# Will this change to a Trainium2 kernel pass its check?

The kernel runs 3 model parts in a row (dcn, ernie, nllbd) on the 8 cores of one Trainium2 chip. It is written with Tile and Bass and kept as a source tree under src/, which a build step joins into one file. The check builds it, runs it in the instruction-level simulator with the race detector on, and compares the outputs with a reference. The source before the change passes.

## The change

~~~diff
--- a/src/schedule.py
+++ b/src/schedule.py
@@ -1,5 +1,4 @@
 from contextlib import ExitStack
-from itertools import islice
 from concourse import mybir
 from src.common import consts, norms, warm
 from src.common.arena import Arena
@@ -78,8 +77,8 @@
         steps(rest)
         store(k, 1, k.done2, k.y1, slice(192, 768))
         k.exchange.finish()
-FILL = {"mo": 3, "x1": 2, "pp": 3, "over": 4, "norm a": 2, "m0": 2, "y0": 2, "norm c": 1, "softmax 1": 1}
-FILL |= {"m1": 3, "y1": 2, "norm m": 1, "hid": 3, "y2": 1}
+FILL = {"mo": 3, "x1": 2, "pp": 3, "over": 4, "norm a": 2, "softmax 0": 2, "m0": 3, "y0": 2}
+FILL |= {"norm c": 1, "softmax 1": 1, "m1": 2, "y1": 1, "norm m": 1, "hid": 2, "y2": 1}
 def steps(work, n=None):
     for _ in work if n is None else range(n):
         if n is not None:
@@ -118,13 +117,11 @@
 def other_work(k, part):
     yield from attention.Attention(k, part, [0, 1], [2], [3]).steps()
     yield from oproj.run(k, part, [0, 1])
+    yield from dcn_out.send(k, [0, 1])
     norms.load_tables(k)
     oproj.peer(k, part, 2)
     yield
-    hidden = mlp.up(k, part, [(2, 3), (0, 1)])
-    yield from islice(hidden, 3)
-    yield from dcn_out.send(k, [0, 1])
-    yield from hidden
+    yield from mlp.up(k, part, [(2, 3), (0, 1)])
     yield from mlp.down(k, part, [[0, 1, 2, 3]] * 2)
     ernie_out.turn(k, part, [0, 1])
     k.done2 = ernie_out.send(k, part)
~~~

## Review

The change reorders dcn_out.send ahead of norms.load_tables, oproj.peer and the whole of mlp.up, and re-keys the FILL table. This read asks how src/schedule.py drives other_work through FILL and steps.

~~~text
$ cat -n src/schedule.py | sed -n '1,80p'
1	from contextlib import ExitStack
2	from itertools import islice
3	from concourse import mybir
4	from src.common import consts, norms, warm
5	from src.common.arena import Arena
6	from src.common.exchange import Exchange
7	from src.common.kernel import Kernel
8	from src.common.pipeline import Pipes
9	from src.common.spmd import Core
10	from src.common.stream import CALM, SLOT, Stream
11	from src.dcn import config as dcn_config
12	from src.dcn import cross, deep, load, norm
13	from src.dcn import out as dcn_out
14	from src.dcn import plan as dcn_plan
15	from src.ernie import attention, mlp, oproj, qkv
16	from src.ernie import config as ernie_config
17	from src.ernie import out as ernie_out
18	from src.ernie import plan as ernie_plan
19	from src.ernie import tables as ernie_tables
20	from src.nllbd import config as nllbd_config
21	from src.nllbd import inputs, layer, memory
22	from src.nllbd import plan as nllbd_plan
23	from src.nllbd import tables as nllbd_tables
24	BF16 = mybir.dt.bfloat16
25	ET = mybir.EngineType
26	STAGES = [
27	    *("dcn.load", "dcn.c0", "dcn.d1", "dcn.c1", "dcn.d2", "dcn.d3", "ernie.qkv"),
28	    *("early.attn", "early.mlp", "nllbd.mem", "nllbd.run", "late.attn", "late.mlp"),
29	]
30	BESIDE = {
31	    "late.attn": {"early.attn", "early.mlp", "nllbd.mem", "nllbd.run"},
32	    "late.mlp": {"early.mlp", "nllbd.mem", "nllbd.run"},
33	}
34	RING = 27
35	def buffers():
36	    ring = [("ring", (128, RING * SLOT // 2), BF16, STAGES[0], STAGES[-1])]
37	    fixed = [(n, s, d, STAGES[0], STAGES[-1]) for n, s, d in consts.BUFFERS]
38	    return ring + fixed + dcn_plan.BUFFERS + ernie_plan.BUFFERS + nllbd_plan.BUFFERS
39	def shards():
40	    return dcn_config.shards() | ernie_config.shards() | nllbd_config.shards()
41	def run(tc, ins, outs):
42	    nc = tc.nc
43	    k = Kernel(tc, ins, outs)
44	    with ExitStack() as stack:
45	        k.arena = Arena(tc, STAGES, buffers(), BESIDE)
46	        k.arena.open(stack)
47	        k.y0 = nc.dram_tensor("y0_rank0", [1024, 1024], BF16)
48	        k.y1 = nc.dram_tensor("y1_rank0", [768, 1024], BF16)
49	        landing = dcn_plan.SHARED + ernie_plan.SHARED + nllbd_plan.SHARED
50	        for name in landing:
51	            k.new(name)
52	        shared = [k[n][:] for n in landing] + [k.y0[:, :], k.y1[:, :]]
53	        me, other = Core(nc.sync), Core(nc.scalar)
54	        load.vectors(k, nc.scalar)
55	        load.fetch(k, load.tiles(k), me, nc.sync)
56	        k.pipes = Pipes(tc)
57	        k.stream = Stream(tc, k.arena.sbuf_pool, k.arena.where["ring"], RING, nc.sync)
58	        dcn = dcn_plan.loads(ins, me)
59	        k.stream.follow(dcn[:4])
60	        k.stream.depth = CALM
61	        k.stream.follow(dcn[4:])
62	        consts.build(k)
63	        k.exchange = stack.enter_context(Exchange(tc, sems=48, shared=shared))
64	        norms.load_tables(k)
65	        stages(k, me, other)
66	def stages(k, me, other):
67	    with k.tc.manual_schedule(engines={ET.PE, ET.Activation, ET.DVE, ET.Pool, ET.SP}):
68	        first_layer(k, me, other)
69	        early, late = ernie_config.EARLY, ernie_config.LATE
70	        qkv.own(k)
71	        steps(k.memory)
72	        k.stream.release("nllbd.memory")
73	        qkv.peer(k)
74	        rest = other_work(k, late)
75	        fill = lambda gap: steps(rest, FILL.get(gap, 0))
76	        front(k, early, fill)
77	        layer.run(k, [4, 5, 6, 7], fill, lambda: stored_early(k))
78	        steps(rest)
79	        store(k, 1, k.done2, k.y1, slice(192, 768))
80	        k.exchange.finish()
~~~

The dcn_out.send generator is what the change moves. This read asks which tiles, banks, exchange calls and engines src/dcn/out.py uses and how many steps it yields.

~~~text
$ cat -n src/dcn/out.py | sed -n '1,80p'
1	from concourse import mybir
2	from src.dcn import config as c
3	BF16 = mybir.dt.bfloat16
4	def send(k, banks):
5	    yo, tiles = k["dcn.yo"], []
6	    for i, (n, at, *_) in enumerate(c.row_tiles(0)):
7	        pt = k.arena.bank(banks[i % len(banks)], (128, c.KT, 128), BF16, name="turn")
8	        for m in range(c.KT):
9	            k.nc.tensor.transpose(pt[:n, m, :], yo[:, m, at : at + n], k.ident[:])
10	        t = k.new(f"dcn.out{i}")
11	        k.nc.vector.tensor_copy(t[:].rearrange("n (f m) -> n m f", m=c.KT), pt[:n])
12	        tiles.append(t)
13	        if i < 2:
14	            yield
15	    def pieces(rank):
16	        cols = slice(rank % 2 * c.HALF, (rank % 2 + 1) * c.HALF)
17	        return [
18	            (c.rows_of(k.y0, tile, cols), t[:], share) for t, tile, share in zip(tiles, c.row_tiles(rank // 2), (4, 6, 6))
19	        ]
20	    k.done0 = k.exchange.to_rank0(pieces)
21	    yield
~~~

The fill callback is handed to layer.run. This read asks at which points src/nllbd/layer.py calls fill, and in what order.

~~~text
$ cat -n src/nllbd/layer.py | sed -n '1,80p'
1	from src.common import warm
2	from src.nllbd import attention, inputs, mlp, proj
3	from src.nllbd import config as c
4	def run(k, banks, fill, halfway):
5	    attention.buffers(k)
6	    x0, x1, x2, out = k["nllbd.take"], k.new("nllbd.x1"), k.new("nllbd.x2"), k.new("nllbd.out")
7	    fill("over")
8	    inputs.norm(k, x0, "a", banks[2:4], fill)
9	    attention.own(k, banks, fill)
10	    fill("m0")
11	    proj.output(k, 0, proj.small(k, "o"), k["nllbd.m0"], "b_o", x0, x1, banks[0], fill)
12	    inputs.norm(k, x1, "c", banks[2:4], fill)
13	    attention.cross(k, banks, fill)
14	    fill("m1")
15	    halfway()
16	    proj.output(k, 1, proj.small(k, "co"), k["nllbd.m1"], "b_co", x1, x2, banks[0], fill)
17	    k.stream.release("nllbd.small")
18	    inputs.norm(k, x2, "m", banks[2:4], fill)
19	    hidden = mlp.up(k, banks[0])
20	    fill("hid")
21	    warm.spin(k, banks[2], 30)
22	    proj.output(k, 2, k.stream.get("nllbd.down")[:].rearrange("p r b n -> p (r b) n"), hidden, "b_down", x2, out, banks[1], fill)
23	    k.stream.release("nllbd.down")
24	    rows = k.outs[2].rearrange("(i j) f -> j i f", j=2)
25	    for j in range(2):
26	        k.nc.sync.dma_start(out=rows[j], in_=out[j * c.PART : (j + 1) * c.PART, :])
~~~

The FILL now has a new key softmax 0. This read asks how many steps src/ernie/attention.py yields and what memory and PSUM banks they use.

~~~text
$ cat -n src/ernie/attention.py | sed -n '1,80p'
1	from concourse import mybir
2	from src.common import softmax
3	from src.ernie import config as c
4	F32, BF16 = mybir.dt.float32, mybir.dt.bfloat16
5	def values(k, bank):
6	    pt = k.arena.bank(bank, (128, c.KEY_TILES, c.DIM), BF16, name="turn")
7	    vt = k.new("ernie.vt")
8	    k.nc.scalar.copy(vt[:], k["ernie.kvall"][:, :, 1, :].rearrange("p j (t n) -> p t j n", n=c.KEYS))
9	    for t in range(c.KEY_TILES):
10	        k.nc.tensor.transpose(pt[:, t, :], vt[:, t].rearrange("p j n -> p (j n)"), k.ident[:])
11	    k.nc.vector.tensor_copy(k.new("ernie.v")[:], pt[:])
12	class Attention:
13	    def __init__(self, k, part, scores, turned, mixed):
14	        self.k, self.part = k, part
15	        self.banks = scores, turned, mixed
16	        if part is c.EARLY:
17	            k.new("ernie.st"), k.new("ernie.tops")
18	        self.p, self.pt, self.mo = (k.new(f"{part.name}.{n}") for n in ("p", "pt", "mo"))
19	    def steps(self):
20	        units = list(enumerate(self.part.units))
21	        flight = []
22	        for unit in units + [None, None]:
23	            flight.append((*unit, self.exponents(*unit, self.scores(*unit))) if unit else None)
24	            oldest, middle, _ = ([None, None] + flight)[-3:]
25	            out = self.product(*oldest[:2]) if oldest else None
26	            if middle:
27	                self.flip(*middle)
28	            if oldest:
29	                self.keep(oldest[1], out)
30	            yield
31	        self.k.exchange.swap([(self.k[f"{self.part.name}.mp"][:], self.mo[:])])
32	        yield
33	    def scores(self, turn, s):
34	        k, nc, tiles = self.k, self.k.nc, s // 2 + 1
35	        keys = k["ernie.kvall"][:, :, 0, :].rearrange("p j (t n) -> p t j n", n=c.KEYS)
36	        rows = k["ernie.q"][:, s].rearrange("p h n -> p (h n)")
37	        banks, out = self.banks[0], []
38	        for first in range(0, tiles, 4):
39	            n = min(4, tiles - first)
40	            at = banks[(first // 4 if tiles > 4 else turn) % len(banks)]
41	            ps = k.arena.bank(at, (128, 4, 4, c.KEYS), F32, name="score")
42	            last = first + n == tiles
43	            nc.tensor.matmul(ps[:, :n], lhsT=rows, rhs=keys[:, first : first + n], start=True, stop=not last)
44	            if last:
45	                nc.tensor.matmul(ps[:, n - 1], lhsT=k.ident[:], rhs=k["ernie.mask"][:, s % 2], start=False, stop=True)
46	            out.append(ps[:, :n].rearrange("p t j n -> p (t j n)"))
47	        return out
48	    def exponents(self, turn, s, ps):
49	        p = self.p[:, turn % 3]
50	        out = [p[:, 4 * i : 4 * i + x.shape[1] // 128].rearrange("p t n -> p (t n)") for i, x in enumerate(ps)]
51	        softmax.exponents(self.k, ps, out, self.k["ernie.st"][:, s], self.k["ernie.tops"][:, s], c.SCALE)
52	        return out
53	    def flip(self, turn, s, p):
54	        k, turned, tiles = self.k, self.banks[1], s // 2 + 1
55	        softmax.normalize(k, p, k["ernie.st"][:, s], k["ernie.tops"][:, s])
56	        pt = k.arena.bank(turned[turn % len(turned)], (128, c.KEY_TILES, 128), BF16, name="turn")
57	        for t in range(tiles):
58	            k.nc.tensor.transpose(pt[:, t, :], self.p[:, turn % 3, t, :], k.ident[:])
59	        k.nc.scalar.copy(self.pt[:, turn % 2, :tiles], pt[:, :tiles])
60	    def product(self, turn, s):
61	        k, mixed, tiles = self.k, self.banks[2], s // 2 + 1
62	        out = k.arena.bank(mixed[turn % len(mixed)], (128, 128), F32, name="mix")
63	        for t in range(tiles):
64	            w = self.pt[:, turn % 2, t, :]
65	            k.nc.tensor.matmul(out[:], lhsT=k["ernie.v"][:, t, :], rhs=w, start=t == 0, stop=t == tiles - 1)
66	        return out
67	    def keep(self, s, out):
68	        at = s * c.ROWS - self.part.first
69	        mo = self.mo[:, :, at : at + c.ROWS]
70	        self.k.nc.vector.tensor_copy(mo, out[:].rearrange("p (h n) -> p h n", n=c.ROWS))
~~~

The send now stands directly behind oproj.run. This read asks what src/ernie/oproj.py run and peer use as banks, exchange and yields.

~~~text
$ cat -n src/ernie/oproj.py | sed -n '1,80p'
1	from concourse import mybir
2	from src.common import norms
3	from src.common.matmul import Accumulators, project, strided
4	from src.ernie import config as c
5	ALU = mybir.AluOpType
6	def run(k, part, banks):
7	    nc, name = k.nc, part.name
8	    w = strided(k.stream.get("ernie.o")[:], c.KT)
9	    acc = Accumulators(k, banks, 512 // (c.KT // len(banks)), c.KT, used=part.n)
10	    for half, mixed in enumerate((k[name + ".mo"], k[name + ".mp"])):
11	        for m in range(c.KT):
12	            project(k, acc, [m], [(w, half * c.HEADS, mixed, c.HEADS)], first=half == 0, last=half == 1)
13	            if m == 1 or half == 0 and m == 3:
14	                yield
15	    x, xo = k.new(name + ".x1"), k.new(name + ".x1o")
16	    for m in range(c.KT):
17	        at = slice(64 + part.first, 64 + part.first + part.n)
18	        nc.vector.tensor_tensor(x[:, m, :], acc(m), k["dcn.yo"][:, m, at], op=ALU.add)
19	    nc.vector.tensor_copy(xo[:], x[:])
20	    k.exchange.die(k[name + ".x1p"][:], lambda rank, q: xo[:], (1, 2, 3))
21	    k.new(name + ".gx"), k.new(name + ".sq")
22	    _scaled(k, part, 0, xo[:])
23	    yield
24	def _scaled(k, part, q, x):
25	    half, pair = q % 2, q // 2
26	    gx, sq = (k[f"{part.name}.{n}"][:, half * c.KT : (half + 1) * c.KT, pair, :] for n in ("gx", "sq"))
27	    norms.gain_and_square(k, x, gx, sq, lambda i: k.ernie_vec.col("g_m", half * c.KT + i))
28	def peer(k, part, bank):
29	    name = part.name
30	    for q in (1, 2, 3):
31	        _scaled(k, part, q, k[name + ".x1p"][:, q - 1])
32	    r, sq = k.new(name + ".r"), k[name + ".sq"][:].rearrange("p b a n -> p b (a n)")
33	    ps = norms.column_sums(k, bank, [sq], 2 * part.n)
34	    norms.rstd(k, r[:], ps[:], c.EPS, scale=1.0 / (2 * c.HALF))
~~~

Memory lifetimes depend on stages. This read asks how src/common/arena.py decides the stage of a buffer and places it.

~~~text
$ cat -n src/common/arena.py | sed -n '1,80p'
1	from concourse import bass, mybir
2	LIMIT = 207 * 1024
3	BANKS = 8
4	BANK_BYTES = 2048
5	def _size(shape, dtype):
6	    n = mybir.dt.size(dtype)
7	    for d in shape[1:]:
8	        n *= d
9	    return -(-n // 64) * 64
10	class Arena:
11	    def __init__(self, tc, stages, buffers, beside):
12	        self.tc, self.where, self.specs, self.when = tc, {}, {}, {}
13	        place = {name: i for i, name in enumerate(stages)}
14	        for name, shape, dtype, first, last in buffers:
15	            assert name not in self.specs, name
16	            self.specs[name] = (shape, dtype)
17	            used = set(stages[place[first] : place[last] + 1])
18	            self.when[name] = used, used.union(*(beside.get(s, ()) for s in used))
19	        self._place()
20	    def _meet(self, a, b):
21	        (a, near_a), (b, near_b) = self.when[a], self.when[b]
22	        return bool(a & near_b or b & near_a)
23	    def _place(self):
24	        size = {n: _size(*spec) for n, spec in self.specs.items()}
25	        for name in sorted(size, key=lambda n: (-size[n], n)):
26	            at = 0
27	            for lo, hi in sorted((self.where[o], self.where[o] + size[o]) for o in self.where if self._meet(o, name)):
28	                if at + size[name] <= lo:
29	                    break
30	                at = max(at, hi)
31	            self.where[name] = at
32	        self.top = max(self.where[n] + size[n] for n in size)
33	        assert self.top <= LIMIT, f"SBUF plan needs {self.top} bytes per partition: {sorted((-s, n) for n, s in size.items())[:50]}"
34	    def open(self, stack):
35	        self.sbuf_pool = stack.enter_context(self.tc.tile_pool(name="arena", bufs=1))
36	        self.psum_pool = stack.enter_context(self.tc.tile_pool(name="banks", bufs=1, space=bass.MemoryType.PSUM))
37	    def sb(self, name):
38	        shape, dtype = self.specs[name]
39	        return self.sbuf_pool.tile(list(shape), dtype, name=name.replace(".", "_"), offset=self.where[name])
40	    def bank(self, index, shape, dtype=mybir.dt.float32, name="acc"):
41	        assert _size(shape, dtype) <= BANK_BYTES and index < BANKS, (index, shape)
42	        return self.psum_pool.tile(list(shape), dtype, name=name, offset=index * BANK_BYTES)
~~~

The send yields three times and sets done0 only in its last segment; layer.run calls halfway after the gap m1; arena places by declared stage. This read asks which stages src/ernie/plan.py declares for late buffers.

~~~text
$ cat -n src/ernie/plan.py | sed -n '1,80p'
1	from concourse import mybir
2	from src.common.stream import Load, halves, packed
3	from src.common.spmd import span
4	from src.ernie import config as c
5	F32, BF16 = mybir.dt.float32, mybir.dt.bfloat16
6	BOTH = (128, 2 * c.KT, c.TOK)
7	QKV, ATTN = "ernie.qkv", "late.attn"
8	BUFFERS = [
9	    ("ernie.vec.raw", (128, 16), BF16, "dcn.load", "dcn.d3"),
10	    ("ernie.vec.cols", (128, 16), F32, "dcn.load", "late.mlp"),
11	    ("ernie.tab.n", (c.TILE, 4, c.DIM // 2), BF16, "dcn.load", "dcn.d3"),
12	    ("ernie.tab.d", (c.TILE, 4, c.DIM), BF16, "dcn.load", "dcn.d3"),
13	    ("ernie.tab", (128, 2, c.TOK), BF16, "dcn.load", QKV),
14	    ("ernie.tabr", (128, 2, c.TOK), F32, QKV, QKV),
15	    ("ernie.turn", (128, 128), BF16, "dcn.load", QKV),
16	    ("ernie.tq", (128, 2), F32, "dcn.load", "dcn.d3"),
17	    ("ernie.tk", (128, 4, c.KEYS), F32, "dcn.load", "dcn.d3"),
18	    ("ernie.mask", (128, 2, 4, c.KEYS), BF16, "dcn.load", ATTN),
19	    ("ernie.sq", BOTH, BF16, QKV, QKV),
20	    ("ernie.r", (128, c.TOK), F32, QKV, QKV),
21	    ("ernie.gx", BOTH, BF16, QKV, QKV),
22	    ("ernie.kv", (128, 2, c.TOK), BF16, QKV, "late.mlp"),
23	    ("ernie.qs", (128, 2, 2, c.TOK), BF16, QKV, QKV),
24	    ("ernie.rope", (128, 2, 2, 2, c.TOK), BF16, QKV, QKV),
25	    ("ernie.kvall", (128, 4, 2, c.TOK), BF16, "dcn.load", ATTN),
26	    ("ernie.vt", (128, c.KEY_TILES, 4, c.KEYS), BF16, QKV, QKV),
27	    ("ernie.v", (128, c.KEY_TILES, c.DIM), BF16, QKV, ATTN),
28	    ("ernie.q", (128, c.UNITS, c.HEADS, c.ROWS), BF16, QKV, ATTN),
29	    ("ernie.st", (128, c.UNITS, 2), F32, QKV, ATTN),
30	    ("ernie.tops", (128, c.UNITS, 2, 2), F32, QKV, ATTN),
31	]
32	SHARED = ["ernie.kvall"]
33	def part_buffers(part):
34	    n, tiles, name = part.n, part.units[0] // 2 + 1, part.name
35	    block = (128, c.KT, n)
36	    attn, rest = name + ".attn", name + ".mlp"
37	    own = [
38	        ("p", (128, 3, tiles, 128), BF16, attn, attn),
39	        ("pt", (128, 2, tiles, 128), BF16, attn, attn),
40	        ("mo", (128, c.HEADS, n), BF16, attn, rest),
41	        ("x1", block, F32, rest, rest),
42	        ("x1o", block, BF16, rest, rest),
43	        ("gx", (128, 2 * c.KT, 2, n), BF16, rest, rest),
44	        ("sq", (128, 2 * c.KT, 2, n), BF16, rest, rest),
45	        ("r", (128, 2 * n), F32, rest, rest),
46	        ("act", (128, 2, 3, part.group, 2 * n), BF16, rest, rest),
47	        ("hid", (128, c.MT, 2 * n), BF16, rest, rest),
48	        ("part", (128, 2, 2, c.KT, n), BF16, rest, rest),
49	        ("yo", block, BF16, rest, rest),
50	        *((f"out{i}", (rows, c.HALF), BF16, rest, rest) for i, rows in enumerate(part.tiles)),
51	    ]
52	    landing = [("mp", (128, c.HEADS, n), BF16), ("x1p", (128, 3, c.KT, n), BF16), ("pp", (128, 4, c.KT, n), BF16)]
53	    own += [(s, shape, d, "dcn.load", rest) for s, shape, d in landing]
54	    return [(f"{name}.{s}", *spec) for s, *spec in own]
55	BUFFERS += part_buffers(c.EARLY) + part_buffers(c.LATE)
56	SHARED += [f"{p.name}.{s}" for p in (c.EARLY, c.LATE) for s in ("mp", "x1p", "pp")]
57	def loads(ins, core):
58	    w = {n: ins[f"ernie_w_{n}"] for n in ("q", "k", "v", "o", "gate", "up", "down")}
59	    own_first = list(enumerate(core.halves(c.HALF)))
60	    def rows(n, start):
61	        return packed(w[n][span(start, c.HALF), :], c.KT)
62	    kv = [(lambda t, h=h, i=i: t[:, h, i], rows(n, start)) for h, start in own_first for i, n in enumerate(("k", "v"))]
63	    out = [Load("ernie.kv", (2, 2, c.KT, c.DIM), kv), *halves("ernie.q", core, w["q"], c.HALF)]
64	    heads = [
65	        (lambda t, h=h: t[:, h * c.HEADS : (h + 1) * c.HEADS], w["o"][span(start, 1024), :].rearrange("(k p) n -> p k n", p=128))
66	        for h, start in enumerate(core.halves(1024))
67	    ]
68	    out.append(Load("ernie.o", (2 * c.HEADS, c.HALF), heads))
69	    for n in ("gate", "up"):
70	        parts = [(lambda t, h=h: t[:, h * c.KT : (h + 1) * c.KT], rows(n, start)) for h, start in own_first]
71	        out.append(Load("ernie." + n, (2 * c.KT, c.HIDDEN), parts))
72	    return out + [Load("ernie.down", (c.MT, 1024), [(lambda t: t[:], packed(w["down"], c.MT))])]
~~~

Hazards named: done0 unset at halfway, bytes of dcn.out shared with a live tile, banks 0 and 1 reused. This read asks for the stages of dcn.yo and dcn.out.

~~~text
$ cat -n src/dcn/plan.py | sed -n '1,80p'
1	from concourse import mybir
2	from src.common.stream import halves
3	from src.dcn import config as c
4	F32, BF16 = mybir.dt.float32, mybir.dt.bfloat16
5	BLOCK = (128, c.KT, c.ROWS)
6	BUFFERS = [
7	    ("dcn.n0", (c.LEAD, 2, c.HALF), BF16, "dcn.load", "dcn.load"),
8	    ("dcn.n1", (c.NEXT, 2, c.HALF), BF16, "dcn.load", "dcn.load"),
9	    ("dcn.n2", (c.NEXT, 2, c.HALF), BF16, "dcn.load", "dcn.load"),
10	    ("dcn.vec.raw", (128, 36), BF16, "dcn.load", "dcn.load"),
11	    ("dcn.vec.cols", (128, 36), F32, "dcn.load", "dcn.d3"),
12	    ("dcn.x0o", BLOCK, BF16, "dcn.load", "dcn.d2"),
13	    ("dcn.x0p", BLOCK, BF16, "dcn.load", "dcn.d2"),
14	    ("dcn.x1o", BLOCK, BF16, "dcn.c0", "dcn.d2"),
15	    ("dcn.x1p", BLOCK, BF16, "dcn.load", "dcn.c1"),
16	    ("dcn.x2o", BLOCK, BF16, "dcn.c1", "dcn.d2"),
17	    ("dcn.x2p", BLOCK, BF16, "dcn.load", "dcn.d2"),
18	    ("dcn.x3o", BLOCK, BF16, "dcn.d2", "dcn.d2"),
19	    ("dcn.h1o", (128, 2 * c.KT, c.ROWS), BF16, "dcn.d1", "dcn.d3"),
20	    ("dcn.h1p", (128, 2 * c.KT, c.ROWS), BF16, "dcn.load", "dcn.d2"),
21	    ("dcn.h2o", BLOCK, BF16, "dcn.d2", "ernie.qkv"),
22	    ("dcn.h2p", BLOCK, BF16, "dcn.load", "dcn.d3"),
23	    ("dcn.tmp", BLOCK, BF16, "dcn.load", "dcn.d2"),
24	    ("dcn.cen", BLOCK, BF16, "dcn.d2", "dcn.d3"),
25	    ("dcn.sq", BLOCK, BF16, "dcn.d2", "dcn.d2"),
26	    ("dcn.stat.o", (128, 2, c.ROWS), F32, "dcn.d2", "ernie.qkv"),
27	    ("dcn.stat.s", (128, 2, c.ROWS), F32, "dcn.d2", "ernie.qkv"),
28	    ("dcn.stat.p", (128, 2, c.ROWS), F32, "dcn.load", "dcn.d3"),
29	    ("dcn.work", BLOCK, F32, "dcn.d3", "dcn.d3"),
30	    ("dcn.t", BLOCK, BF16, "dcn.d3", "dcn.d3"),
31	    ("dcn.ab", (128, 2, c.ROWS), BF16, "dcn.d3", "dcn.d3"),
32	    ("dcn.small", (128, 3, c.ROWS), F32, "dcn.d3", "dcn.d3"),
33	    ("dcn.yo", BLOCK, BF16, "dcn.d3", "late.mlp"),
34	    ("dcn.yp", (128, c.KT, 2 * c.NEXT), BF16, "dcn.load", "ernie.qkv"),
35	    ("dcn.out0", (c.LEAD, c.HALF), BF16, "late.attn", "late.attn"),
36	    ("dcn.out1", (c.NEXT, c.HALF), BF16, "late.attn", "late.attn"),
37	    ("dcn.out2", (c.NEXT, c.HALF), BF16, "late.attn", "late.attn"),
38	]
39	SHARED = ["dcn.x1p", "dcn.x2p", "dcn.h1p", "dcn.h2p", "dcn.stat.p", "dcn.yp"]
40	def loads(ins, core):
41	    sizes = {"d2": 2 * c.HALF}
42	    names = ("c0", "d1", "c1", "c2", "d2", "d3")
43	    return [load for n in names for load in halves("dcn." + n, core, ins["dcn_w_" + n], sizes.get(n, c.HALF))]
~~~

The count of steps decides whether done0 is set before halfway reads it. This read asks how many units the late part has and which sizes KT and MT and group take.

~~~text
$ cat -n src/ernie/config.py | sed -n '1,70p'
1	from dataclasses import dataclass
2	STRIDE = 4
3	TOK = 192
4	TILE = 96
5	HALF = 512
6	KT = HALF // 128
7	HEADS = 8
8	DIM = 128
9	ROWS = 16
10	UNITS = TOK // ROWS
11	KEYS = 32
12	KEY_TILES = TOK // KEYS
13	HIDDEN = 768
14	MT = HIDDEN // 128
15	SCALE = 0.088388348
16	EPS = 1e-6
17	NEG = -(2.0**30)
18	@dataclass(frozen=True)
19	class Part:
20	    name: str
21	    first: int
22	    n: int
23	    group: int
24	    tiles: tuple
25	    @property
26	    def span(self):
27	        return slice(self.first, self.first + self.n)
28	    @property
29	    def units(self):
30	        return list(reversed(range(self.first // ROWS, (self.first + self.n) // ROWS)))
31	EARLY = Part("early", 0, 48, 3, (48,))
32	LATE = Part("late", 48, 144, 1, (72, 72))
33	def shards():
34	    die = ("core_b", "hbm")
35	    out = {f"ernie_w_{n}": (None, "hbm") for n in ("q", "k", "v", "o")}
36	    out |= {f"ernie_w_{n}": (None, die) for n in ("gate", "up")}
37	    return out | {"ernie_w_down": (die, None)}
38	def rows_of(view, first, n, at):
39	    return view.rearrange("(n s) f -> n s f", s=STRIDE)[first : first + n, at, :].rearrange("n o f -> n (o f)")
~~~

Lines 35 to 37 of src/dcn/plan.py put dcn.out0 to dcn.out2 in late.attn, while late sq, r, act and hid are in late.mlp, so Arena may overlap them. The stages of the nllbd side decide which bytes meet late tiles. This read asks which buffers src/nllbd/plan.py declares and in which stages.

~~~text
$ cat -n src/nllbd/plan.py | sed -n '1,80p'
1	from concourse import mybir
2	from src.common.stream import Load, packed
3	from src.nllbd import config as c
4	F32, BF16 = mybir.dt.float32, mybir.dt.bfloat16
5	ALL = (128, c.KT, c.POS)
6	WIDE = (c.POS, 1024)
7	NORMS = ("g_a", "b_a", "g_c", "b_c", "g_m", "b_m")
8	OWN = ("b_q", "b_k", "b_cq", "b_ck", "b_up")
9	BIAS_ROWS = ("b_v", "b_cv", "b_o", "b_co", "b_down")
10	ROWS = 8 * len(NORMS) + 4 + 4
11	SMALL = {"memory": ("ck", "cv"), "small": ("q", "k", "v", "o", "cq", "co")}
12	MEM, RUN = "dcn.d3", "nllbd.run"
13	BUFFERS = [
14	    ("nllbd.vec.raw", (128, ROWS), BF16, "dcn.load", MEM),
15	    ("nllbd.vec.cols", (128, ROWS), F32, "dcn.load", RUN),
16	    ("nllbd.rows", (1, len(BIAS_ROWS), 128), BF16, "dcn.load", RUN),
17	    ("nllbd.tq", (c.POS, 1), F32, "dcn.load", MEM),
18	    ("nllbd.tk", (c.POS, c.POS), F32, "dcn.load", MEM),
19	    ("nllbd.mask", (c.POS, c.POS), BF16, "dcn.load", RUN),
20	    ("nllbd.mem.n", (128, c.MEM_TILES, 1024), BF16, "dcn.c1", MEM),
21	    ("nllbd.mem.t", (128, c.KT, c.MEM), BF16, MEM, "ernie.qkv"),
22	    ("nllbd.ck", (128, c.MEM), BF16, MEM, RUN),
23	    ("nllbd.cv", (128, c.MEM_TILES, c.OWN), BF16, MEM, RUN),
24	    ("nllbd.take", WIDE, BF16, "dcn.load", RUN),
25	    ("nllbd.x1", WIDE, F32, RUN, RUN),
26	    ("nllbd.x2", WIDE, F32, RUN, RUN),
27	    ("nllbd.xn", WIDE, BF16, RUN, RUN),
28	    ("nllbd.bn", (c.POS, 2, 6), F32, RUN, RUN),
29	    ("nllbd.mv", (c.POS, 4), F32, RUN, RUN),
30	    ("nllbd.h", ALL, BF16, RUN, RUN),
31	    ("nllbd.qk", (128, 2, c.POS), BF16, RUN, RUN),
32	    ("nllbd.v", (c.POS, 1, c.OWN), BF16, RUN, RUN),
33	    ("nllbd.p", (c.POS, 2, c.MEM), BF16, RUN, RUN),
34	    ("nllbd.pt", (128, 2, c.MEM_TILES, c.POS), BF16, RUN, RUN),
35	    ("nllbd.st", (c.POS, 4, 2), F32, RUN, RUN),
36	    ("nllbd.tops", (c.POS, 4, 2, 2), F32, RUN, RUN),
37	    ("nllbd.mix", (128, 2, c.POS), BF16, RUN, RUN),
38	    ("nllbd.y", (c.POS, 3, c.OWN), BF16, RUN, RUN),
39	    ("nllbd.hid", (128, 4 * c.POS), BF16, RUN, RUN),
40	    ("nllbd.out", WIDE, BF16, RUN, RUN),
41	]
42	LANDING = [
43	    *((f"nllbd.m{i}", ALL, BF16, "dcn.load", RUN) for i in range(2)),
44	    *((f"nllbd.y{i}", (c.POS, 8, c.OWN), BF16, "dcn.load", RUN) for i in range(3)),
45	    ("nllbd.hall", (128, 8, 4 * c.POS), BF16, "dcn.load", RUN),
46	]
47	BUFFERS += LANDING
48	SHARED = ["nllbd.take", *(name for name, *_ in LANDING)]
49	def loads(ins, core):
50	    w = {n: ins["nllbd_w_" + n] for names in (*SMALL.values(), ("up", "down")) for n in names}
51	    rows = {n: packed(a, c.KT) for n, a in w.items()}
52	    for n in ("o", "co"):
53	        rows[n] = w[n].rearrange("(k p) n -> p k n", p=128)
54	    rows["down"] = w["down"].rearrange("(r p b) n -> p r b n", r=8, b=4)
55	    def several(load):
56	        parts = [(lambda t, i=i: t[:, i], rows[n]) for i, n in enumerate(SMALL[load])]
57	        return Load("nllbd." + load, (len(parts), 8, 128), parts)
58	    up = Load("nllbd.up", (8, c.HIDDEN), [(lambda t: t[:], rows["up"])])
59	    down = Load("nllbd.down", (8, 4, 128), [(lambda t, r=r: t[:, r], rows["down"][:, r]) for r in range(8)])
60	    return [several("memory"), several("small"), up, down]
~~~

The arena sorts by size and name, so each buffer size enters the placement. This read asks for the nllbd constants POS, MEM, KT, OWN and MEM_TILES.

~~~text
$ cat -n src/nllbd/config.py | sed -n '1,40p'
1	POS = 96
2	PART = POS // 2
3	KT = 8
4	DIM = 64
5	HEADS = 2
6	OWN = HEADS * DIM
7	MEM = 384
8	MEM_TILES = MEM // 128
9	HIDDEN = 512
10	SCALE = 0.125
11	EPS = 1e-5
12	NEG = -(2.0**30)
13	ALL = ("core_a", "core_b", "hbm")
14	def shards():
15	    cols = (None, ALL)
16	    out = {f"nllbd_w_{n}": cols for n in ("q", "k", "v", "o", "cq", "ck", "cv", "co", "up", "down")}
17	    out |= {f"nllbd_b_{n}": (ALL,) for n in ("q", "k", "v", "o", "cq", "ck", "cv", "co", "up", "down")}
18	    return out
~~~

Lines 10 to 33 of arena.py with the printed shapes place late.sq (4608 bytes) and dcn.out0 to dcn.out2 (3 x 1024) all from 23040 past the ring. Does the documentation say what a new tile over a still used one causes?

~~~text
$ grep -rnE 'offset=|overlap|[Rr]eleased|[Dd]eadlock|stale' docs
(library or docs, not printed)
~~~

The peer half still writes and reads late.sq after the moved send. This grep asks what norms.gain_and_square and column_sums do with sq and on which engines.

~~~text
$ grep -rnE 'def |sq|nc\.|engine|vector|gpsimd' src/common/norms.py
5:def load_tables(k):
6:    k.nc.scalar.preload_act_table_set(TABLES)
7:def rstd(k, work, var, eps, scale=1.0, out=None):
8:    k.nc.scalar.activation(work, var, ACT.Ln, bias=k.eps[eps][: work.shape[0], :], scale=scale)
9:    k.nc.scalar.activation(work if out is None else out, work, ACT.Exp, scale=-0.5)
10:def column_sums(k, bank, parts, width):
14:        k.nc.tensor.matmul(ps[:], lhsT=k.ones[:], rhs=x, start=i == 0, stop=i == len(blocks) - 1)
16:def gain_and_square(k, x, gx, sq, cols):
18:        k.nc.vector.tensor_scalar(gx[:, i, :], x[:, i, :], cols(i), None, op0=ALU.mult)
19:    k.nc.vector.tensor_tensor(sq, x, x, op=ALU.mult)
20:def over(ap, n):
~~~

norms.py line 19 writes sq on vector. This grep asks, in the page 02-tile, what Tile does with a new tile whose offset meets a tile used afterwards.

~~~text
$ grep -rnE '(tile\(.*|`)offset(=|`).*|Deadlock detected' docs/trainium-docs/programming-models/02-tile.md
(library or docs, not printed)
~~~

02-tile.md lines 48 and 206 bear on the question: the first write of a tile placed with offset= waits for the last use of tiles written earlier on its bytes, and the order written in a manual schedule must be able to run: where the slot awaited by one instruction is freed by nothing but a later one on its own engine, the compile ends in a deadlock. Does the check stop there?

## Verdict

1. The change moves dcn_out.send from after three steps of mlp.up to directly behind oproj.run, ahead of oproj.peer, and changes FILL.
2. done0: late attention has 9 + 2 + 1 = 12 steps, oproj.run 4, send sets done0 in its third, step 19. The new FILL gives 3+2+3+4+2+2+3+2+1+1+2 = 25 steps up to m1, before halfway. The done0 hazard is closed.
3. Bytes: dcn.out0 to dcn.out2 are late.attn (dcn/plan.py 35-37), late.sq is late.mlp (ernie/plan.py 44); BESIDE does not join these stages. Worked through arena.py 23-31 with the printed shapes, counted from the ring's end: late.sq is 23040 to 27648, the three dcn.out tiles are 23040 to 26112. They overlap.
4. Before, oproj.peer had written and read late.sq for the last time when dcn.out0 was written. Now oproj.run has written its q=0 part, then send's vector.tensor_copy (dcn/out.py 11) writes dcn.out0, and afterwards _scaled writes sq on vector (norms.py 19) and column_sums reads it.
5. By 02-tile.md line 48 the first write of dcn.out0 waits for the last use of late.sq. That use follows vector writes which stand behind this copy on the vector engine: a cycle, refused at build.
6. Still open, not decisive: banks 0 and 1 are taken by tiles in emitted order, likely with Tile's waits; the build stops first.

Forecast: deadlock.

## The check

~~~text
tile_stack_dcn_ernie_nllbd.py: 39 modules, 1482 lines
E   concourse.bass_interp.DeadlockException: Deadlock detected!
E   Tile dcn_out0_4147 (needed by I-4148, InstTensorCopy from src/dcn/out.py:11) is waiting for a slot of tag 'offset=133632 bytes=1024 bufs=1 align_bytes=32' of pool 'arena' (bufs=1); live tiles on the bytes of that tag's free slots: late_sq_4120.
E   Tile turn_4156 (needed by I-4157, InstMatmult from src/dcn/out.py:9) is waiting for a slot of tag 'offset=0 bytes=2048 bufs=1 align_bytes=32' of pool 'banks' (bufs=1); all of that tag's slots are held by turn_4142.
E   If the tiles on a line above must be live at the same time, raise bufs= for their tag or give some of them another tag.
E   If tiles on the same bytes must be live at the same time, give one of them other bytes, for example with offset= or a larger ring window.
Core 0 deadlocked waiting for tile slot dcn_out0_4147 (space=SB, bytes=131072, tag=Some("offset=133632 bytes=1024 bufs=1 align_bytes=32_arena_95")) in I-4148
Core 0 deadlocked waiting for tile slot turn_4156 (space=PSUM, bytes=262144, tag=Some("offset=0 bytes=2048 bufs=1 align_bytes=32_banks_98")) in I-4157
(cores stuck: [0]; every core's waits and its program are in check.log)
1 failed
~~~

## Finding the cause

The check was refused at the build as a deadlock: dcn_out0 waits for bytes held by late_sq, at offset 133632, which is 27 x 4096 plus 23040. Does keeping the three dcn.out tiles off the late.mlp bytes let the changed order build and pass?

The message names dcn_out0, first written by the copy of src/dcn/out.py:11, waiting for a slot at offset 133632 whose bytes late_sq still holds. late.sq is created and partly written at the end of oproj.run (oproj.py 21-22) and the rest of it is written, and then the whole read, in oproj.peer (oproj.py 31-33). src/dcn/plan.py 35-37 declares dcn.out0 to dcn.out2 in late.attn alone, so Arena gave them bytes of late.sq, a late.mlp buffer. The line that set it off is the moved "yield from dcn_out.send(k, [0, 1])" in other_work, which now stands before oproj.peer. The copy waits for the last use of late.sq, and that use follows vector work emitted after the copy. The wait of turn on bank 0 is a result of this, since the copy must read the held tile.

~~~diff
--- a/src/dcn/plan.py
+++ b/src/dcn/plan.py
@@ -32,9 +32,9 @@
     ("dcn.small", (128, 3, c.ROWS), F32, "dcn.d3", "dcn.d3"),
     ("dcn.yo", BLOCK, BF16, "dcn.d3", "late.mlp"),
     ("dcn.yp", (128, c.KT, 2 * c.NEXT), BF16, "dcn.load", "ernie.qkv"),
-    ("dcn.out0", (c.LEAD, c.HALF), BF16, "late.attn", "late.attn"),
-    ("dcn.out1", (c.NEXT, c.HALF), BF16, "late.attn", "late.attn"),
-    ("dcn.out2", (c.NEXT, c.HALF), BF16, "late.attn", "late.attn"),
+    ("dcn.out0", (c.LEAD, c.HALF), BF16, "late.attn", "late.mlp"),
+    ("dcn.out1", (c.NEXT, c.HALF), BF16, "late.attn", "late.mlp"),
+    ("dcn.out2", (c.NEXT, c.HALF), BF16, "late.attn", "late.mlp"),
 ]
 SHARED = ["dcn.x1p", "dcn.x2p", "dcn.h1p", "dcn.h2p", "dcn.stat.p", "dcn.yp"]
 def loads(ins, core):
~~~

The build likely accepts the kernel, since dcn.out0 to dcn.out2 now lie apart from every late.mlp buffer, and the SBUF plan likely stays below 207 x 1024 bytes. The check likely passes with the moved send and the new FILL kept.

~~~text
tile_stack_dcn_ernie_nllbd.py: 39 modules, 1482 lines
Relative error of output 0 in the simulator: 4.282e-03
Relative error of output 1 in the simulator: 5.280e-03
Relative error of output 2 in the simulator: 6.239e-03
1 passed
~~~

## Why

The moved dcn_out.send copies into dcn.out0 on the vector engine after oproj.run has written part of late.sq and before oproj.peer writes the rest on that engine and reads it. dcn.out0 was declared in late.attn alone and late.sq in late.mlp, so Arena let them share bytes. The copy waited for the last use of late.sq, which needed vector writes behind the copy; the build stopped with late_sq live. With the three dcn.out tiles declared through late.mlp, and the move and new FILL kept, the check passed; the runs do not isolate dcn.out0 from the other two. In these runs dcn.out0 on bytes of late.sq failed with its copy emitted between oproj.run and oproj.peer; the copy after oproj.peer, or separate bytes, held.

Read before the verdict: src/schedule.py:1-80, src/dcn/out.py:1-80, src/nllbd/layer.py:1-80, src/ernie/attention.py:1-80, src/ernie/oproj.py:1-80, src/common/arena.py:1-80, src/ernie/plan.py:1-80, src/dcn/plan.py:1-80, src/ernie/config.py:1-70, src/nllbd/plan.py:1-80, src/nllbd/config.py:1-40.
